# Will this change to a Trainium2 kernel pass its check?

The kernel runs 3 model parts in a row (bitnet, griffin, tinyllama) on the 8 cores of one Trainium2 chip. It is written with Tile and Bass and kept as a source tree under src/, which a build step joins into one file. The check builds it, runs it in the instruction-level simulator with the race detector on, and compares the outputs with a reference. The source before the change passes.

## The change

~~~diff
--- a/src/tinyllama/attend.py
+++ b/src/tinyllama/attend.py
@@ -57,12 +57,13 @@
             cols = slice(16 * pair, 16 * pair + 16)
             for j in range(6):
                 if j < 5:
-                    lhsT, rhs = t.v[:, j, 2 * pair : 2 * pair + 2].rearrange("p b e -> p (b e)"), t.pT[:, j, cols]
+                    slot = t.v[:, j] if j < 3 else t.w[:, j - 3]
+                    lhsT, rhs = slot[:, 2 * pair : 2 * pair + 2].rearrange("p b e -> p (b e)"), t.pT[:, j, cols]
                 else:
                     lhsT, rhs = t.v2[:].rearrange("p b e -> p (b e)"), t.pTn[:, cols]
                 inst = nc.tensor.matmul(out[:, cols], lhsT=lhsT, rhs=rhs, start=j == 0, stop=j == 5)
         n = f.pe.up(inst)
-        s.finish(f.pe, n, t.v, t.v2, t.pT, t.pTn, f.consts.ones)
+        s.finish(f.pe, n, t.v, t.w, t.v2, t.pT, t.pTn, f.consts.ones)
         nc.scalar.wait_ge(f.pe.sem, summed)
         at = f.act.up(nc.scalar.activation(out=t.inv[:], in_=total, func=ACT.Ln))
         s.finish(f.act, at, f.banks[3])
--- a/src/tinyllama/loads.py
+++ b/src/tinyllama/loads.py
@@ -3,8 +3,8 @@
 def past(f, t):
     k, v = f.ins["tinyllama_k_past"][:, 0], f.ins["tinyllama_v_past"][:, 0]
     slots = v.rearrange("b (p j) e -> j p b e", j=5)
-    parts = [(t.v[:, j], slots[j]) for j in range(5)]
-    return (t.k, [(t.k[:], k.rearrange("b (p j) e -> p b (j e)", j=5))]), (t.v, parts[:3]), (t.v, parts[3:])
+    v = [(to, [(to[:, j], slots[first + j]) for j in range(count)]) for to, first, count in ((t.v, 0, 3), (t.w, 3, 2))]
+    return (t.k, [(t.k[:], k.rearrange("b (p j) e -> p b (j e)", j=5))]), *v
 def keys_values(f, w):
     parts = []
     for i, name in enumerate(("tinyllama_w_k", "tinyllama_w_v")):
--- a/src/tinyllama/plan.py
+++ b/src/tinyllama/plan.py
@@ -6,7 +6,8 @@
     "mask": ("fix", 5984, [128, 2, 24]),
     "sq": ("last", 19456, [128, 2, 48]),
     "k": ("deep", 0, [128, 24, 320]),
-    "v": ("deep", 15360, [128, 5, 24, 64]),
+    "v": ("deep", 15360, [128, 3, 24, 64]),
+    "w": ("deep", 24576, [128, 2, 24, 64]),
     "kT": ("tail", 0, [128, 12, 640]),
     "x": ("front", 14176, [64, 256]),
 }
~~~

## Review

The diff splits the tile t.v of src/tinyllama/plan.py into t.v with three slots and a new tile t.w at offset 24576 of the region "deep". Starting from that hunk: which regions and shapes does the whole plan file give?

~~~text
$ cat -n src/tinyllama/plan.py | sed -n '1,70p'
1	from src.common.arena import F32, landing
2	EARLY = {
3	    "stats": ("fix", 5408, [8, 48], F32),
4	    "row": ("last", 19648, [1, 48], F32),
5	    "z": ("fix", 5792, [128, 2, 48]),
6	    "mask": ("fix", 5984, [128, 2, 24]),
7	    "sq": ("last", 19456, [128, 2, 48]),
8	    "k": ("deep", 0, [128, 24, 320]),
9	    "v": ("deep", 15360, [128, 5, 24, 64]),
10	    "kT": ("tail", 0, [128, 12, 640]),
11	    "x": ("front", 14176, [64, 256]),
12	}
13	LATE = {
14	    **landing("xG", "stem", 16384, [128, 4, 2, 48]),
15	    **landing("mixG", "front", 1536, [128, 4, 4, 24]),
16	    "mixT": ("front", 8992, [128, 2, 4, 4, 24]),
17	    "yG": ("front", 3072, [64, 8, 256]),
18	    "rbc": ("front", 7168, [128, 24], F32),
19	    "qn": ("front", 7264, [128, 4, 24]),
20	    "kvn": ("front", 7456, [128, 24]),
21	    "q": ("front", 7520, [128, 6, 96]),
22	    "k2": ("front", 8672, [128, 24]),
23	    "v2": ("front", 8736, [24, 2, 64]),
24	    "p0": ("front", 8992, [128, 664]),
25	    "p1": ("front", 10336, [128, 664]),
26	    "pT": ("front", 11680, [128, 5, 192]),
27	    "pTn": ("front", 13600, [24, 192]),
28	    "mix": ("front", 13984, [128, 4, 24]),
29	    "y": ("front", 14688, [64, 256]),
30	    "part": ("front", 15200, [128, 8], F32),
31	    "peak": ("front", 15232, [128, 2], F32),
32	    "rot": ("front", 15360, [128, 128]),
33	    "inv": ("front", 15616, [128, 192], F32),
34	}
35	WEIGHTS = {
36	    "wq0": ("last", 0, [128, 8, 512]),
37	    "wq1": ("last", 8192, [128, 8, 512]),
38	    "wkv": ("deep", 30720, [128, 16, 128]),
39	    "wo": ("front", 24576, [128, 16, 256]),
40	}
~~~

The plan shows v at 15360 with 5*24*64 two-byte elements, likely to 30720, where wkv begins; the split gives 15360 to 24576 and 24576 to 30720 in "deep". Following t.v, EARLY and loads.past from the diff: who uses them, and what calls past?

~~~text
$ grep -rnE '\bt\.(v|w)\b|EARLY|\bpast\(|loads\.|import loads|"deep"' src
src/schedule.py:2:from src.bitnet import loads as bitnet_loads
src/schedule.py:14:from src.griffin import loads as griffin_loads
src/schedule.py:20:from src.tinyllama import loads as tiny_loads
src/schedule.py:26:from src.tinyllama.plan import EARLY, LATE
src/schedule.py:33:    e, t, tw = f.place("early", EARLY), f.place("late", LATE), f.place("tinyllama_w", TINYLLAMA_WEIGHTS)
src/schedule.py:39:    hidden, lower = bitnet_loads.gate_weights(f, w), bitnet_loads.down_weights(f, w)
src/schedule.py:40:    griffin_hidden = griffin_loads.hidden(f, gw)
src/schedule.py:41:    f.stream.load("bitnet_tokens", bitnet_loads.tokens(f, m), engine=f.nc.scalar)
src/schedule.py:45:    f.stream.load("bitnet_tables", bitnet_loads.tables(f, m), engine=f.nc.scalar)
src/schedule.py:50:    f.stream.load("bitnet_heads", bitnet_loads.heads(f, w))
src/schedule.py:56:        large, small = bitnet_loads.out_weights(f, w), bitnet_loads.own_columns(f, m) + vectors.rest_loads(f, 2)
src/schedule.py:77:    f.stream.load("behind_z", lower + griffin_loads.branches(f, gw) + griffin_hidden[:3], behind=b.zG2[:1])
src/schedule.py:83:        late = griffin_loads.gate_r(f, gw) + griffin_loads.gate_i(f, gw) + griffin_loads.out(f, gw) + griffin_hidden[3:]
src/schedule.py:84:        f.stream.load("griffin_weights", late + griffin_loads.down(f, gw), behind=[b.sum1], share=THIN)
src/schedule.py:106:    k, *v = tiny_loads.past(f, e)
src/schedule.py:120:    f.stream.load("behind_z1", [k] + tiny_loads.queries(f, tw) + tiny_loads.keys_values(f, tw), behind=g.zG0)
src/schedule.py:148:    f.stream.load("behind_x3", tiny_loads.out(f, w), behind=t.xG)
src/common/arena.py:12:    "deep": 34816,
src/tinyllama/plan.py:2:EARLY = {
src/tinyllama/plan.py:8:    "k": ("deep", 0, [128, 24, 320]),
src/tinyllama/plan.py:9:    "v": ("deep", 15360, [128, 5, 24, 64]),
src/tinyllama/plan.py:38:    "wkv": ("deep", 30720, [128, 16, 128]),
src/tinyllama/loads.py:3:def past(f, t):
src/tinyllama/loads.py:6:    parts = [(t.v[:, j], slots[j]) for j in range(5)]
src/tinyllama/loads.py:7:    return (t.k, [(t.k[:], k.rearrange("b (p j) e -> p b (j e)", j=5))]), (t.v, parts[:3]), (t.v, parts[3:])
src/tinyllama/loads.py:17:        loads.append((t, [(t[:], chunks(rows))]))
src/tinyllama/attend.py:60:                    lhsT, rhs = t.v[:, j, 2 * pair : 2 * pair + 2].rearrange("p b e -> p (b e)"), t.pT[:, j, cols]
src/tinyllama/attend.py:65:        s.finish(f.pe, n, t.v, t.v2, t.pT, t.pTn, f.consts.ones)
src/bitnet/plan.py:53:        BACK[f"part{_i}{_j}"] = ("stem" if _i < 2 else "deep", _at + 4 * _n * _j + 8192 * (_i == 2), [128, 2, _n])
src/bitnet/plan.py:60:    "wg0": ("deep", 0, [128, 8, 496]),
src/bitnet/plan.py:61:    "wu0": ("deep", 7936, [128, 8, 368]),
src/bitnet/plan.py:62:    "wg1": ("deep", 13824, [128, 8, 496]),
src/bitnet/plan.py:63:    "wu1": ("deep", 21760, [128, 8, 368]),
src/bitnet/plan.py:64:    "wg2": ("deep", 27648, [128, 4, 496]),
src/bitnet/plan.py:65:    "wu2": ("deep", 31616, [128, 4, 368]),
src/bitnet/loads.py:28:        loads.append((t, parts))
src/bitnet/loads.py:31:        loads.append((t, [(t[:], q[1280 * half : 1280 * (half + 1), bass.ds(group * 512 + 256 * pair, 256)].rearrange("(k p) c -> p k c", p=128))]))
src/bitnet/loads.py:39:        loads.append((t, columns(f, t, lambda cols: src[:, cols].rearrange("(g h p) c -> h p g c", h=4, p=128)[h])))
src/bitnet/loads.py:55:        loads.append((t, [tuple(x.rearrange("p (a c) -> p a c", c=512) for x in (out, src[rows, :]))]))
~~~

The grep gives loads.past one caller, src/schedule.py:106, which unpacks k and a list v; attend.py:60 and 65 use t.v. Region "deep" also holds wg, wu and part tiles of src/bitnet/plan.py. Following that caller: in which streams, behind what and on which engine are the two v groups loaded?

~~~text
$ cat -n src/schedule.py | sed -n '76,152p'
76	        exchange(wire, (b.zG0, b.zG1, b.zG2), (b.z0, b.z1, b.z2), squares=(b.stats, b.row))
77	    f.stream.load("behind_z", lower + griffin_loads.branches(f, gw) + griffin_hidden[:3], behind=b.zG2[:1])
78	    warm.wait(f, "z", 8)
79	    with gather(f, spreads=[g.xG0, g.xG1, (g.statsx, g.statsx)], shares=[b.sum0, b.sum1], hops=2) as wire:
80	        gate_up.run(f, b, w)
81	        down.parts(f, b, w)
82	        shares(wire, (b.sum0, down.sources(b, 0)), (b.sum1, down.sources(b, 1)))
83	        late = griffin_loads.gate_r(f, gw) + griffin_loads.gate_i(f, gw) + griffin_loads.out(f, gw) + griffin_hidden[3:]
84	        f.stream.load("griffin_weights", late + griffin_loads.down(f, gw), behind=[b.sum1], share=THIN)
85	        down.sums(f, b, g)
86	        halves(wire, (g.xG0, g.xG1), (g.z0, g.z1), "s0 s1 s2 h0 h1", squares=(g.statsx, g.row))
87	    down.rest_parts(f, b, w)
88	    prepare.run(f, g)
89	def exchange_heads(f, wire, m, landings, mixes, heads, order):
90	    pieces = []
91	    for h in heads:
92	        spare = (f.consts.zero[:16, :8], m.spare[:, h])
93	        pieces.append(Piece((landings[h], landings[h]), mixes[h][:], place=lambda t, r, far: t[:, r], senders=GROUPS, spare=spare))
94	    wire.hops(pieces, order)
95	def exchange(wire, landings, sources, squares, small=False, **more):
96	    pieces = [Piece(landing, source[:], small=small) for landing, source in zip(landings, sources)]
97	    order = [(1, i) for i in range(len(pieces) + 1)] + [(2, i) for i in range(len(pieces)) if not small]
98	    wire.hops(pieces + [row(*squares)], order, **more)
99	def halves(wire, landings, sources, order, squares=None):
100	    pieces = [Piece(landing, source[:]) for landing, source in zip(landings, sources)] + ([row(*squares)] if squares else [])
101	    wire.hops(pieces, [("sh".index(step[0]) + 1, int(step[1])) for step in order.split()])
102	def shares(wire, *sums, **more):
103	    order = [((r, r + 1), i) for i in range(len(sums)) for r in (0, 2, 4, 6)]
104	    wire.hops([Share(*one) for one in sums], order, **more)
105	def griffin(f, b, g, w, e, t, tw):
106	    k, *v = tiny_loads.past(f, e)
107	    with gather(f, spreads=[g.uG0, g.uG1]) as wire:
108	        branches.run(f, g, w)
109	        halves(wire, (g.uG0, g.uG1), (g.u0, g.u1), "s0 h0 s1 h1")
110	        warm.wait(f, "u", 3, bank=2)
111	    with gather(f, spreads=[g.mG0, g.mG1, g.zG0, g.zG1, (g.statsz, g.statsz)], hops=2) as wire:
112	        gates.run(f, g, w)
113	        halves(wire, (g.mG0, g.mG1), (g.m0, g.m1), "s0 h0 s1 h1")
114	        f.ids.read(f.nc.scalar)
115	        warm.wait(f, "m", 9)
116	        griffin_mix_out.run(f, g, w, b.y, 0)
117	        warm.wait(f, "m1", 3)
118	        griffin_mix_out.run(f, g, w, b.y, 1)
119	        halves(wire, (g.zG0, g.zG1), (g.zz0, g.zz1), "s0 h0 s1 s2 h1", squares=(g.statsz, g.row))
120	    f.stream.load("behind_z1", [k] + tiny_loads.queries(f, tw) + tiny_loads.keys_values(f, tw), behind=g.zG0)
121	    warm.wait(f, "z1", 3)
122	    back, rows = f.place("bitnet_back", hand_back.PLAN), hand_back.landing(f)
123	    own, last = f.place("griffin_back", griffin_back.PLAN), griffin_back.landing(f)
124	    with gather(f, spreads=[t.xG, (e.stats, e.stats)], shares=[g.sum1, g.sum0, b.sum2], home=[rows[:], last[:]], hops=4) as wire:
125	        shares(wire, (b.sum2, down.sources(b, 2)))
126	        f.stream.load("values", v[:1])
127	        griffin_gate_up.run(f, g, w)
128	        griffin_down.parts(f, g, w, 1)
129	        f.stream.load("values_too", v[1:], engine=f.nc.scalar)
130	        shares(wire, (g.sum1, griffin_down.sources(g, 1)))
131	        griffin_gate_up.last(f, g, w)
132	        tiny_prepare.rotation(f, t)
133	        down.rest_sums(f, b)
134	        tiny_prepare.turn_keys(f, e, range(8), (6, 7, 2, 3, 6, 7, 2, 3))
135	        griffin_down.second(f, g, e)
136	        exchange(wire, (t.xG,), (e.z,), squares=(e.stats, e.row), small=True, settle=True)
137	        hand_back.turn(f, b, back)
138	        griffin_back.turn(f, g, own, 1)
139	        griffin_down.parts(f, g, w, 0)
140	        home = [(lambda r: hand_back.own_place(rows, r), back.own[:]), (lambda r: hand_back.shared_place(rows, r), back.shared[:])]
141	        home += [(lambda r: griffin_back.place(last, 1, r), own.own1[:])]
142	        shares(wire, (g.sum0, griffin_down.sources(g, 0)), home=home, filled=[rows[:], last[128:, :]])
143	    residual.turn(f, g, e)
144	    tiny_prepare.turn_keys(f, e, range(8, 12), (5, 6, 7, 1))
145	    return own, rows, last
146	def tinyllama(f, e, t, w, g, own, rows, last):
147	    t = t.__class__({**vars(t), **vars(e)})
148	    f.stream.load("behind_x3", tiny_loads.out(f, w), behind=t.xG)
149	    with gather(f, spreads=[t.mixG], home=[t.yG[:LAST], last[:128, :]], hops=2) as wire:
150	        qkv.run(f, t, w)
151	        hand_back.store(f, rows)
152	        griffin_back.store(f, last, 1)
~~~

The loads go through f.stream.load while the tiles come from f.place. Following those two names: where are load, place and finish defined in src?

~~~text
$ grep -rnE 'def (load|place|finish|begin|claim|landing|own|need|wait|up|arena)\b|class ' src
src/griffin/hand_back.py:5:def landing(f):
src/griffin/hand_back.py:7:def place(rows, h, r):
src/griffin/gate_up.py:25:def finish(f, g, w, s, h, j):
src/common/ids.py:1:class Ids:
src/common/warm.py:7:def wait(f, name, count, bank=7):
src/common/arena.py:23:class Arena:
src/common/arena.py:29:    def place(self, name, zone, at, shape, dtype=BF16):
src/common/arena.py:37:class Places:
src/common/arena.py:42:def landing(name, zone, at, shape, dtype=BF16):
src/common/lines.py:2:class Line:
src/common/lines.py:5:    def up(self, inst, by=1):
src/common/lines.py:9:class Section:
src/common/lines.py:12:    def finish(self, line, value, *tensors):
src/common/frame.py:6:class Frame:
src/common/frame.py:16:    def place(self, prefix, table):
src/common/stream.py:14:class Stream:
src/common/stream.py:41:    def load(self, name, loads, engine=None, behind=(), share=WIDE):
src/common/tables.py:6:def load(f, name):
src/common/exchange.py:17:class Wire:
src/common/exchange.py:64:class Share:
src/common/exchange.py:69:class Piece:
src/tinyllama/qkv.py:29:def own(f, engine, ap):
src/build.py:43:class Module:
src/build.py:112:            self.edit(n.lineno, line.index(n.name.encode(), line.index(b"class " if isinstance(n, ast.ClassDef) else b"def ", n.col_offset) + 4), n.name, self.prefix + n.name)
src/build.py:158:def load(name):
src/build.py:181:    def place(name):
src/bitnet/down.py:32:def finish(f, b, w, s):
src/bitnet/hand_back.py:5:def landing(f):
~~~

Lines 120 to 133 of src/schedule.py load slots 0 to 2 as "values" on the default engine and slots 3 to 4 as "values_too" on scalar; the grep puts load at src/common/stream.py:41. How does load enter its tiles, and which semaphore does each load raise?

~~~text
$ cat -n src/common/stream.py | sed -n '1,75p'
1	from concourse import bass
2	from src.common.lines import Line, section
3	RING = 8
4	WIDE = 16384
5	HALF = 8192
6	THIN = 4096
7	def near_far(f, t, src, view, cols=slice(None), out=slice(None)):
8	    half, parts = src.shape[0] // 2, []
9	    for other in (False, True):
10	        rows = src[bass.ds(f.ids.die(f.nc.sync, other) * half, half), cols]
11	        n = t.shape[1] // 2
12	        parts.append((t[:, n * other : n * (other + 1), out], view(rows)))
13	    return (t, parts)
14	class Stream:
15	    def __init__(self, f):
16	        self.f = f
17	        self.ring = [Line(f.tc, f"load{i}") for i in range(RING)]
18	        self.gate = Line(f.tc, "gate")
19	        self.turn = 0
20	        self.fine = False
21	    def issue(self, s, loads, after=None, engine=None, share=WIDE):
22	        engine = engine or self.f.nc.sync
23	        if after and loads:
24	            engine.wait_ge(after[0].sem, after[1])
25	        for tensor, parts in loads:
26	            line = self.ring[self.turn % RING]
27	            self.turn += 1
28	            if line.at:
29	                engine.wait_ge(line.sem, line.at)
30	            for out, src in (piece for part in parts for piece in self.pieces(*part, share)):
31	                line.up(engine.dma_start(out=out, in_=src), 16)
32	            s.finish(line, line.at, tensor)
33	    def pieces(self, out, src, share):
34	        if not self.fine or len(out.shape) != 3 or out.shape[0] < 64:
35	            return [(out, src)]
36	        rows, row = out.shape[1], out.shape[0] // 16 * out.shape[2] * 2
37	        count = min(rows, max(1, round(rows * row / share)))
38	        cuts = max(1, row // share) if count == rows else 1
39	        spans, width = [slice(rows * k // count, rows * (k + 1) // count) for k in range(count)], out.shape[2] // cuts
40	        return [(out[:, span, width * c : width * (c + 1)], src[:, span, width * c : width * (c + 1)]) for span in spans for c in range(cuts)]
41	    def load(self, name, loads, engine=None, behind=(), share=WIDE):
42	        with section(self.f, name) as s:
43	            if behind:
44	                sp = self.f.nc.sync
45	                s.finish(self.gate, self.gate.up(sp.keepalive_nop([sp.lower_ap(t[:]) for t in behind])), *behind)
46	            self.issue(s, loads, engine=engine, share=share)
~~~

The earlier grep shows src/bitnet/plan.py lines 53 and 60 to 65 putting part tiles and wg and wu tiles into "deep". Following that region from the diff: which bytes do these tenants take, and which of them lie under 15360 to 24576 and under 24576 to 30720?

~~~text
$ cat -n src/bitnet/plan.py | sed -n '36,80p'
36	    "sq": ("work", 4800, [128, 800]),
37	    "rbc": ("work", 6400, [128, 320], F32),
38	    "rem": ("work", 9600, [128, 320]),
39	    "y": ("work", 10240, [128, 2, 320]),
40	    "y2": ("work", 11520, [128, 160]),
41	    "xr": ("wide", 14848, [128, 288], F32),
42	    "stats": ("last", 16384, [8, 320], F32),
43	    "row": ("stem", 18432, [1, 320], F32),
44	    **landing("zG0", "stem", 0, [128, 4, 320]),
45	    **landing("zG1", "stem", 5120, [128, 4, 320]),
46	    **landing("zG2", "stem", 10240, [128, 4, 160]),
47	}
48	for _j in range(3):
49	    BACK[f"hid{_j}"] = ("work", 7680 + 640 * _j, [128, 320])
50	for _i, (_at, _n) in enumerate(((0, 256), (4096, 256), (8192, 288))):
51	    BACK[f"sum{_i}"] = ("wide", _at, [128, 8, _n])
52	    for _j in range(4):
53	        BACK[f"part{_i}{_j}"] = ("stem" if _i < 2 else "deep", _at + 4 * _n * _j + 8192 * (_i == 2), [128, 2, _n])
54	for _b in (0, 1):
55	    for _i, _n in enumerate(("g", "g2", "u")):
56	        BACK[f"{_n}{_b}"] = ("pair", 8192 + 1280 * (3 * _b + _i), [128, 320], F32)
57	WEIGHTS = {
58	    "wkv0": ("front", 0, [128, 10, 256]),
59	    "wkv1": ("front", 5120, [128, 10, 256]),
60	    "wg0": ("deep", 0, [128, 8, 496]),
61	    "wu0": ("deep", 7936, [128, 8, 368]),
62	    "wg1": ("deep", 13824, [128, 8, 496]),
63	    "wu1": ("deep", 21760, [128, 8, 368]),
64	    "wg2": ("deep", 27648, [128, 4, 496]),
65	    "wu2": ("deep", 31616, [128, 4, 368]),
66	}
67	for _i in range(4):
68	    WEIGHTS[f"wq{_i}"] = ("front", 10240 + 5120 * _i, [128, 10, 256])
69	    WEIGHTS[f"wo{_i}"] = ("side", 3840 * _i, [128, 5, 384])
70	for _j in range(4):
71	    WEIGHTS[f"wd{_j}"] = ("tail", 5120 * _j, [128, 2560])
~~~

The earlier greps list class Arena in src/common/arena.py at 23 and the size of "deep" as 34816 in line 12. Following the placement of the split tile: is a tile a separate framework tile with its own release wait, or a raw address, and is the offset in bytes?

~~~text
$ cat -n src/common/arena.py | sed -n '1,60p'
1	from concourse import mybir
2	BF16, F32 = mybir.dt.bfloat16, mybir.dt.float32
3	BYTES = {BF16: 2, F32: 4}
4	SIZES = {
5	    "fix": 6144,
6	    "stem": 28160,
7	    "front": 32768,
8	    "work": 14336,
9	    "wide": 21120,
10	    "side": 16384,
11	    "pair": 16384,
12	    "deep": 34816,
13	    "tail": 21504,
14	    "last": 21184,
15	}
16	def _starts():
17	    out, at = {}, 0
18	    for zone, size in SIZES.items():
19	        out[zone] = at
20	        at += size
21	    return out, at
22	STARTS, TOTAL = _starts()
23	class Arena:
24	    def __init__(self, nc, stack):
25	        self.nc = nc
26	        self.base = (nc.sbuf_base + 31) // 32 * 32
27	        stack.enter_context(nc.sbuf_tensor("arena", [128, TOTAL + 32], mybir.dt.uint8))
28	        self.banks = [nc.alloc_psum_tensor(f"bank{i}", [128, 512], F32) for i in range(8)]
29	    def place(self, name, zone, at, shape, dtype=BF16):
30	        size = BYTES[dtype]
31	        for n in shape[1:]:
32	            size *= n
33	        assert at % 32 == 0 and at + size <= SIZES[zone], f"{name}: {at} + {size} is past the end of {zone}"
34	        return self.nc.alloc_sbuf_tensor_at(name, list(shape), dtype, offset=self.base + STARTS[zone] + at)
35	    def place_all(self, prefix, table):
36	        return Places({name: self.place(f"{prefix}_{name}", *row) for name, row in table.items()})
37	class Places:
38	    def __init__(self, tensors):
39	        self.__dict__.update(tensors)
40	        for name in [n[:-5] for n in tensors if n.endswith("_near")]:
41	            self.__dict__[name] = (tensors[name + "_near"], tensors[name + "_far"])
42	def landing(name, zone, at, shape, dtype=BF16):
43	    size = BYTES[dtype]
44	    for n in shape[1:]:
45	        size *= n
46	    return {f"{name}_near": (zone, at, shape, dtype), f"{name}_far": (zone, at + size, shape, dtype)}
47	def narrow(bank, cols):
48	    return bank[:, : cols // 2].bitcast(BF16)
~~~

The diff adds t.w to the finish of src/tinyllama/attend.py line 65. Following that hunk: in what section are t.v and the other tiles read?

~~~text
$ cat -n src/tinyllama/attend.py | sed -n '28,85p'
28	    rows = ROWS[i]
29	    return f.pe.up(nc.tensor.matmul(rest[:, 128:], lhsT=f.consts.ident[:rows, :rows], rhs=t.mask[:rows, i, :], start=False, stop=True))
30	def turn(f, t, s, soft):
31	    nc, eye = f.nc, f.consts.ident
32	    first, second = narrow(f.banks[1], 576).rearrange("p (j r) -> p j r", j=3), narrow(f.banks[2], 576).rearrange("p (j r) -> p j r", j=3)
33	    for p, at, rows, softened in ((t.p0, 0, 128, soft[0]), (t.p1, 128, 64, soft[1])):
34	        nc.tensor.wait_ge(f.act.sem, softened)
35	        for j in range(6):
36	            out, keys = (first, second)[j // 3][:, j % 3, :], 128 if j < 5 else OWN
37	            inst = nc.tensor.transpose(out[:keys, at : at + rows], p[:rows, 128 * j : 128 * j + keys], eye[:rows, :rows])
38	            if j == 2 and at:
39	                half = f.pe.up(inst)
40	    n = f.pe.up(inst)
41	    s.finish(f.pe, n, t.p0, t.p1)
42	    nc.vector.wait_ge(f.pe.sem, half)
43	    a = f.dve.up(nc.vector.tensor_copy(out=t.pT[:, 0:3, :], in_=first))
44	    nc.scalar.wait_ge(f.pe.sem, n)
45	    f.act.up(nc.scalar.copy(out=t.pT[:, 3:5, :], in_=second[:, :2, :]))
46	    b = f.act.up(nc.scalar.copy(out=t.pTn[:], in_=second[:OWN, 2, :]))
47	    s.finish(f.dve, a, f.banks[1], t.pT)
48	    s.finish(f.act, b, f.banks[2], t.pT, t.pTn)
49	def values(f, t):
50	    nc, out, total = f.nc, f.banks[0], f.banks[3][:, :192]
51	    with section(f, "tinyllama_values") as s:
52	        for j in range(6):
53	            ones, rhs = (f.consts.ones[:], t.pT[:, j, :]) if j < 5 else (f.consts.ones[:OWN], t.pTn[:])
54	            inst = nc.tensor.matmul(total, lhsT=ones, rhs=rhs, start=j == 0, stop=j == 5)
55	        summed = f.pe.up(inst)
56	        for pair in range(12):
57	            cols = slice(16 * pair, 16 * pair + 16)
58	            for j in range(6):
59	                if j < 5:
60	                    lhsT, rhs = t.v[:, j, 2 * pair : 2 * pair + 2].rearrange("p b e -> p (b e)"), t.pT[:, j, cols]
61	                else:
62	                    lhsT, rhs = t.v2[:].rearrange("p b e -> p (b e)"), t.pTn[:, cols]
63	                inst = nc.tensor.matmul(out[:, cols], lhsT=lhsT, rhs=rhs, start=j == 0, stop=j == 5)
64	        n = f.pe.up(inst)
65	        s.finish(f.pe, n, t.v, t.v2, t.pT, t.pTn, f.consts.ones)
66	        nc.scalar.wait_ge(f.pe.sem, summed)
67	        at = f.act.up(nc.scalar.activation(out=t.inv[:], in_=total, func=ACT.Ln))
68	        s.finish(f.act, at, f.banks[3])
69	        nc.scalar.wait_ge(f.act.sem, at)
70	        nc.vector.wait_ge(f.act.sem, f.act.up(nc.scalar.activation(out=t.inv[:], in_=t.inv[:], func=ACT.Exp, scale=-1.0)))
71	        split = lambda x: x[:, :192].rearrange("p (q b j h) -> p b h j q", q=12, b=2, h=2)
72	        view, inv, mixed = split(out), split(t.inv), t.mix[:].rearrange("p j (q b) -> p b j q", b=2)
73	        nc.vector.wait_ge(f.pe.sem, n)
74	        for bp in (0, 1):
75	            for hp in (0, 1):
76	                own = slice(64 * bp, 64 * bp + 64)
77	                n = f.dve.up(nc.vector.tensor_tensor(out=mixed[64 * hp : 64 * hp + 64, bp], in0=view[own, bp, hp], in1=inv[own, bp, hp], op=OP.mult))
78	        s.finish(f.dve, n, t.mix, t.inv, out)
~~~

Issue waits on the issuing engine for its ring line if that line's count is not zero, and finish names each tensor; the zones are raw byte offsets from line 34 of arena.py. The part2 tiles take 16384 to 20992, under v alone; wu1 and wg2 lie under w. Following section and finish: what orders a section against earlier tensors at the same bytes?

~~~text
$ cat -n src/common/lines.py | sed -n '1,40p'
1	from contextlib import contextmanager
2	class Line:
3	    def __init__(self, tc, name):
4	        self.sem, self.at = tc.alloc_semaphore(name), 0
5	    def up(self, inst, by=1):
6	        inst.then_inc(self.sem, by)
7	        self.at += by
8	        return self.at
9	class Section:
10	    def __init__(self):
11	        self.done = {}
12	    def finish(self, line, value, *tensors):
13	        self.done.setdefault((line.sem, value), []).extend(t[:] for t in tensors)
14	@contextmanager
15	def section(f, name):
16	    lines = f.engines + f.stream.ring + [f.stream.gate]
17	    for line in lines:
18	        line.at = 0
19	    s = Section()
20	    with f.tc.tile_critical(name=name, done=s.done):
21	        yield s
22	        for line in lines:
23	            if line.at:
24	                s.done.setdefault((line.sem, line.at), [])
~~~

Section resets every line to zero and hands the finish list to tile_critical as done, with whole-tensor views; how earlier tensors at the same bytes are tracked is not in those lines. Following tile_critical: where does the library define it?

~~~text
$ grep -rnE 'tile_critical|critical.*(done|semaphore|clear|depend|overlap|wait|order)|done.*critical' lib/concourse
(library or docs, not printed)
~~~

The grep placed the definition of tile_critical at lib/concourse/tile_rust.pyi line 849; how done orders sections is not yet shown. Following the tile_critical that src/common/lines.py line 20 opens: by tensor or by address does a section wait for earlier tenants?

~~~text
$ cat -n lib/concourse/tile_rust.pyi | sed -n '845,924p'
(library or docs, not printed)
~~~

The stub at 849 to 855 gives the signature of tile_critical with done but not how overlaps are ordered, so that question stays open. Following the same parameter done from src/common/lines.py line 20: what do the docs say on waits between sections that share bytes or a semaphore, and on a section's entry?

~~~text
$ grep -rnE 'done=|`done`|tile_critical' docs
(library or docs, not printed)
~~~

The docs grep shows, in 02-tile.md line 147, that values count from a section's entry and sections may share a semaphore; line 160 covers left-out tensors. How overlapping tensors are ordered was not shown and stays open.

## Verdict

1. The change splits early v of "deep" into v (3*24*64*2 = 9216 bytes, 15360 to 24576) and w (2*24*64*2 = 6144 bytes, 24576 to 30720). wkv starts at 30720, so the new tiles do not overlap each other or wkv (src/tinyllama/plan.py lines 9 and 38).
2. Before, "values" and "values_too" (src/schedule.py lines 126 and 129) both named t.v, so the second load likely waited for the first, and through it for the part2 tiles. Now it names w alone.
3. Earlier tenants: part20 to part23 take 16384 to 20992 (src/bitnet/plan.py lines 50 to 53), under v only. Under w lie wu1 (to 27648) and wg2 (27648 to 31616). Their readers' finish lines were not read; Tile likely orders same-address tensors named in done. This is open.
4. Reader: the values section of attend.py reads slots 3 and 4 from w and now names w in finish; src/common/stream.py line 32 names w for the load. Both sides are listed, and slot numbers match.
5. Semaphores: load count and turn order are unchanged, and the two loads take consecutive ring lines of eight. Lines restart at zero per section; the docs allow sharing. Ordering against the previous user of the scalar load's line was not read, so it is open but likely covered by Tile.
6. The change likely removes a wait on scalar and adds none seen, so a cycle is unlikely. The weightiest risk is step 3; it likely comes out ordered.

Forecast: passes.

## The check

~~~text
tile_stack_bitnet_griffin_tinyllama.py: 45 modules, 1883 lines
Relative error of output 0 in the simulator: 6.164e-03
Relative error of output 1 in the simulator: 7.805e-03
Relative error of output 2 in the simulator: 7.827e-03
1 passed
~~~

## What the pass rests on

The changed kernel passes, and the output does not show how w is ordered after the tensors that held its bytes. Following the docs grep, which pointed to 02-tile.md lines 135 to 160: what does Tile do with tensors listed in done and overlapping addresses?

~~~text
$ cat -n docs/trainium-docs/programming-models/02-tile.md | sed -n '133,166p'
(library or docs, not printed)
~~~

The earlier tenants of the bytes of w are wu1 and wg2, by src/bitnet/plan.py lines 63 and 64. Which lines of src/bitnet name the gate and up weights in a finish?

~~~text
$ grep -rnE 'finish\(|wg|wu' src/bitnet
src/bitnet/down.py:13:        s.finish(f.pool, f.pool.up(f.nc.gpsimd.memset(w.wd2[:REPEATS], 0.0)), w.wd2)
src/bitnet/down.py:29:        finish(f, b, w, s)
src/bitnet/down.py:32:def finish(f, b, w, s):
src/bitnet/down.py:33:    s.finish(f.pe, f.pe.at, w.wd0, w.wd1, w.wd2, w.wd3, b.hid0, b.hid1, b.hid2, b.rem)
src/bitnet/down.py:42:            s.finish(f.pe, ready, landing, f.consts.ident)
src/bitnet/down.py:45:            s.finish(f.dve, n, bank, b.y, b.x1)
src/bitnet/down.py:48:            s.finish(f.act, f.act.up(nc.scalar.activation(out=z[:, 0, :], in_=b.y[:, 0, tokens], func=ACT.Copy, scale=col(f, "griffin_g_a", 0))), z)
src/bitnet/down.py:49:            s.finish(f.dve, f.dve.up(nc.vector.tensor_scalar(out=z[:, 1, :], in0=b.y[:, 1, tokens], scalar1=col(f, "griffin_g_a", 1), scalar2=None, op0=OP.mult)), z)
src/bitnet/down.py:52:        s.finish(f.act, f.act.at, b.y, f.vectors.cols)
src/bitnet/down.py:53:        s.finish(f.dve, f.dve.at, b.y, f.vectors.cols)
src/bitnet/down.py:60:        s.finish(f.dve, f.dve.up(f.nc.vector.tensor_copy(out=b.xr[:, 128:], in_=b.x1[:, at : at + n])), b.xr, b.x1)
src/bitnet/down.py:66:        finish(f, b, w, s)
src/bitnet/down.py:70:        s.finish(f.pe, ready, b.sum2, f.consts.ident)
src/bitnet/down.py:75:        s.finish(f.dve, n, b.y, b.y2, b.xr, f.banks[1])
src/bitnet/mix_out.py:23:        s.finish(f.pe, f.pe.at, *used, *(f.banks[i] for i in (0, 1, 4)))
src/bitnet/mix_out.py:28:        s.finish(f.pe, f.pe.at, *used)
src/bitnet/mix_out.py:34:            s.finish(f.act, n, zs[j])
src/bitnet/mix_out.py:35:        s.finish(f.dve, f.dve.at, m.xT, b.x1, *(f.banks[i] for i in (0, 1, 4)))
src/bitnet/mix_out.py:39:        s.finish(f.act, f.act.at, f.vectors.cols)
src/bitnet/rope.py:14:    s.finish(f.pe, f.pe.at, m.css, f.consts.ident)
src/bitnet/rope.py:15:    s.finish(f.act, n, f.banks[0])
src/bitnet/rope.py:33:    s.finish(f.dve, n, bank)
src/bitnet/rope.py:36:    s.finish(f.dve, n, swap, t1, t2, out, m.turns)
src/bitnet/rope.py:42:    s.finish(f.act, f.act.at, f.banks[6])
src/bitnet/rope.py:47:    s.finish(f.pe, n, m.vT, f.consts.ident)
src/bitnet/rope.py:51:    s.finish(f.dve, f.dve.at, m.v, m.rs, f.banks[7])
src/bitnet/plan.py:60:    "wg0": ("deep", 0, [128, 8, 496]),
src/bitnet/plan.py:61:    "wu0": ("deep", 7936, [128, 8, 368]),
src/bitnet/plan.py:62:    "wg1": ("deep", 13824, [128, 8, 496]),
src/bitnet/plan.py:63:    "wu1": ("deep", 21760, [128, 8, 368]),
src/bitnet/plan.py:64:    "wg2": ("deep", 27648, [128, 4, 496]),
src/bitnet/plan.py:65:    "wu2": ("deep", 31616, [128, 4, 368]),
src/bitnet/lift.py:30:        s.finish(f.pe, f.pe.at, *x, c.ident, w.wkv0, w.wkv1, f.banks[3], f.banks[6], m.hT)
src/bitnet/lift.py:31:        s.finish(f.act, f.act.at, m.junk, m.ss, m.rs, c.eps, *x)
src/bitnet/lift.py:32:        s.finish(f.dve, f.dve.at, m.hT, f.vectors.first_cols, *f.banks[:3])
src/bitnet/lift.py:33:        s.finish(f.pool, f.pool.at, m.cs, m.css, m.rs)
src/bitnet/lift.py:36:        s.finish(f.dve, f.dve.up(f.nc.vector.memset(m.ss[:], 1.0)), m.ss)
src/bitnet/lift.py:73:        s.finish(f.pe, f.pe.at, m.xo, m.xs, f.consts.ident)
src/bitnet/lift.py:74:        s.finish(f.act, f.act.at, m.xT, f.banks[5])
src/bitnet/loads.py:43:    for j, (a, b) in enumerate(((w.wg0, w.wu0), (w.wg1, w.wu1), (w.wg2, w.wu2))):
(56 lines in all)
~~~

Tile likely orders the load of w after the uses of wu1 and wg2, while the grep did not print the finish lines naming those two. Ordering cannot keep two live tiles in the same bytes. Does the check fail once w starts 1536 bytes earlier, inside slot 2 of v?

v and w are both live from their loads until the values section reads them, so only distinct bytes keep their contents. The offset 24576 is exactly the end of v (15360 + 3*24*64*2). At 23040 w starts in slot 2 of v, which spans 21504 to 24576, halfway through its 24 batches. The load of w, likely after the load of v, overwrites batches 12 to 23, and the matmul in src/tinyllama/attend.py then reads bytes of v last written through w.

~~~diff
--- a/src/tinyllama/plan.py
+++ b/src/tinyllama/plan.py
@@ -7,7 +7,7 @@
     "sq": ("last", 19456, [128, 2, 48]),
     "k": ("deep", 0, [128, 24, 320]),
     "v": ("deep", 15360, [128, 3, 24, 64]),
-    "w": ("deep", 24576, [128, 2, 24, 64]),
+    "w": ("deep", 23040, [128, 2, 24, 64]),
     "kT": ("tail", 0, [128, 12, 640]),
     "x": ("front", 14176, [64, 256]),
 }
~~~

Likely a bad read: the build should accept the alias, and the simulator should report that the PE matmul of the values section reads early_v at bytes potentially conflicting with early_w, likely from pair 6 on.

~~~text
tile_stack_bitnet_griffin_tinyllama.py: 45 modules, 1883 lines
E   concourse.bass_interp.WorkerFailure: Worker process crashed during simulation: 2 (exit code 1), 3 (exit code 1), 4 (exit code 1), 6 (exit code 1), 7 (exit code 1), 8 (exit code 1)
E   Worker 2 raised RuntimeError: Attempt to read data for sbuf tensor timed_kernel/early_v_298 (id: 211) accessed memory that's potentially conflicting with
E     - timed_kernel/early_w_299 (debug: Some(OpDebugInfo(OpDebugInfoData { op_name: None, tensorizer_id: None, filename: Some("tile_stack_bitnet_griffin_tinyllama.py"), lineno: Some(37), bass_funcname: Some("common_arena__Arena.place"), kernel_name: Some("test_tile_stack_bitnet_griffin_tinyllama:timed_kernel"), 
E    [len(self.mem_ids) = 255]
E   caused by RuntimeError: in instruction I-22153: OpDebugInfo(OpDebugInfoData { op_name: None, tensorizer_id: None, filename: Some("tile_stack_bitnet_griffin_tinyllama.py"), lineno: Some(1527), bass_funcname: Some("tinyllama_attend__values"), kernel_name: Some("test_tile_stack_bitnet_griffin_tinyllama:timed_kernel"), 
E   (The other workers' errors are in this exception's `raised`, and on stderr.)
1 failed
~~~

## Why

In src/tinyllama/plan.py, v now ends at 24576 (15360 + 3*24*64*2), where w starts, and w ends at 30720 (24576 + 2*24*64*2), where wkv starts. The changed kernel passed. With only the offset of w moved, to 23040, worker 2 reported, in tinyllama_attend__values, a read of early_v potentially conflicting with early_w. That bears out the placement. The runs do not isolate what orders the load of w after the uses of wu1 and wg2, which held its bytes before, nor whether t.w in the finish of src/tinyllama/attend.py is needed.

In these runs, the kernel passed with the five value slots on distinct bytes, in one tile or two, and failed when slots 2 and 3 shared 1536 bytes.

Read before the verdict: src/tinyllama/plan.py:1-70, src/schedule.py:76-152, src/common/stream.py:1-75, src/bitnet/plan.py:36-80, src/common/arena.py:1-60, src/tinyllama/attend.py:28-85, src/common/lines.py:1-40, lib/concourse/tile_rust.pyi:845-924.
